# Will this change to a Trainium2 kernel pass its check?

The kernel runs 3 model parts in a row (stable3, qwenmoe, mobilellm) on the 8 cores of one Trainium2 chip. It is written with Tile and Bass and kept as a source tree under src/, which a build step joins into one file. The check builds it, runs it in the instruction-level simulator with the race detector on, and compares the outputs with a reference. The source before the change passes.

## The change

~~~diff
--- a/src/common/consts.py
+++ b/src/common/consts.py
@@ -1,7 +1,7 @@
 import ml_dtypes
 import numpy as np
 from src.common.norms import EPS
-from src.common.types import CORES
+from src.common.types import BF16, CORES, F32
 OWN = 12
 def tables():
     p = np.arange(128)
@@ -11,6 +11,14 @@
 def picks():
     t, i, core = np.arange(8 * OWN)[None, :, None], np.arange(OWN)[None, None, :], np.arange(CORES)[:, None, None]
     return t == OWN * (core // 2) + i
+def buffers(a, extra):
+    a.add("consts", (128, sum(t.shape[1] for t in (tables() | extra).values())), BF16, "start", "end")
+    a.add("picks", (8 * OWN, OWN), BF16, "start", "end")
+    a.add("ones", (128, 128), BF16, "start", "end")
+    a.add("ones32", (128, 128), F32, "start", "q_gate_up")
+    a.add("one", (128, 1), F32, "start", "end")
+    a.add("eps", (128, 1), F32, "start", "end")
+    a.bank("warm_ps", (128, 512), F32, 3)
 class Consts:
     def __init__(self, k, extra):
         self.k, self.at = k, {}
--- a/src/common/exchange.py
+++ b/src/common/exchange.py
@@ -1,6 +1,6 @@
 from src.common.types import EVERY_CORE
 class Exchange:
-    def __init__(self, k, out, stream=None):
+    def __init__(self, k, out, stream):
         self.k, self.out = k, out
         self.block = k.tc.collective(replica_groups=EVERY_CORE, shared_outs=[out], sems=1, stream=stream)
         self.cc = self.block.__enter__()
--- a/src/common/gains.py
+++ b/src/common/gains.py
@@ -1,4 +1,4 @@
-from src.common.types import BF16
+from src.common.types import BF16, F32
 VECTORS = [("stable3_g_m", 20, 5), ("stable3_b_m", 20, 5), ("qwenmoe_g_m", 16, 16), ("mobilellm_g_a", 9, 3), ("mobilellm_g_m", 9, 3)]
 COLUMNS = sum(n for _, n, _ in VECTORS)
 def load(k):
@@ -21,6 +21,8 @@
         at += n
     raise KeyError(name)
 def buffers(a):
+    a.add("gains", (128, COLUMNS), F32, "s_norm", "end")
+    a.bank("gains_ps", (128, COLUMNS), F32, 5)
     for name, n, step in VECTORS:
         a.add(f"raw_{name}", (n // step, 128 * step), BF16, "start", "s_norm")
 
--- a/src/mobilellm/finish.py
+++ b/src/mobilellm/finish.py
@@ -5,7 +5,7 @@
     parts = k.buf("m_parts")
     exchange.send(k.buf("m_part")[:], lambda r: parts[:, r, :, :])
 def run(k):
-    keep_warm(k, 5)
+    keep_warm(k, 2)
     with Section(k, "m_finish") as s:
         nc, own, parts, yT, y = k.nc, k.buf("m_part"), k.buf("m_parts"), k.buf("m_yT"), k.buf("m_y")
         ps = k.bank("m_y_ps")
--- a/src/mobilellm/mlp.py
+++ b/src/mobilellm/mlp.py
@@ -6,12 +6,12 @@
 from src.common.types import ACT
 from src.common.views import steps
 from src.mobilellm.config import BATCH, FC, HALVES, K, SEQS, STEP, WIDTH
-def run(k):
+def run(k, meanwhile):
     with Section(k, "m_mlp", banks=(2, 3, 4, 5, 6, 7)) as s:
         x = [k.bank(f"m_x3_ps{i}") for i, (lo, hi) in enumerate(HALVES)]
         summed = add_pairs(k, s, x)
         h_done, sq_done = norm(k, s, x, summed)
-        down(k, s, products(k, s, h_done, sq_done))
+        down(k, s, products(k, s, h_done, sq_done, meanwhile))
 def add_pairs(k, s, x):
     zs, done = k.buf("m_zs"), []
     for ps, (lo, hi) in zip(x, HALVES):
@@ -33,7 +33,7 @@
     for ps, (lo, hi) in zip(x, HALVES):
         s.mark("act", nc.scalar.copy(x3[:, lo:hi, :], ps[:]))
     return h_done, sq_done
-def products(k, s, h_done, sq_done):
+def products(k, s, h_done, sq_done, meanwhile):
     nc, h, t, r, sq = k.nc, k.buf("m_h"), k.buf("m_t"), k.buf("m_r3"), k.buf("m_sq3")
     ss, ready = k.bank("m_ss3_ps"), {}
     ps = {name: k.bank(f"m_{name}_ps") for name, bank in (("gate", 7), ("up", 4))}
@@ -47,6 +47,7 @@
                 total = s.mark("pe", accumulate(k, ss[:], [(k.const.ones[:], sq[:, j, :]) for j in range(K)]))
         ready[name] = s.mark("pe", mm)
         s.free(w, ready[name])
+    meanwhile(s)
     s.wait("dve", total)
     s.wait("dve", inverse_root_by_steps(k, s, r[:, 0, :], ss[:], WIDTH, r[:, 1, :], r[:, 2, :]))
     factor = r[:, 0, :].unsqueeze(1).to_broadcast([128, FC, BATCH])
--- a/src/mobilellm/plan.py
+++ b/src/mobilellm/plan.py
@@ -79,6 +79,6 @@
     views = (lambda t: t[0:E, 0:GROUP, :], lambda t: t[E : 2 * E, 0:GROUP, :], lambda t: t[0:E, GROUP:, :])
     return [Load("m_wo", (128, CHUNKS, WIDTH), BF16, [(view, w[h]) for h, view in enumerate(views)])]
 SHAPES = {"gate": (128, K, HIDDEN), "up": (128, K, HIDDEN), "down": (128, FC, WIDTH)}
-def mlp(k, names):
-    return [Load(f"m_w{n}", SHAPES[n], BF16, [(by_step, rows(k, f"w_{n}"))]) for n in names]
+def mlp(k):
+    return [Load(f"m_w{n}", SHAPES[n], BF16, [(by_step, rows(k, f"w_{n}"))]) for n in SHAPES]
 
--- a/src/qwenmoe/plan.py
+++ b/src/qwenmoe/plan.py
@@ -15,7 +15,7 @@
         a.add(f"q_gate{i}", (128, len(PARTS), TOKENS), F32, "q_gate_up", "q_gate_up")
         a.add(f"q_sg{i}", (128, len(PARTS), TOKENS), F32, "q_gate_up", "q_gate_up")
         a.add(f"q_up{i}", (128, len(PARTS), TOKENS), F32, "q_gate_up", "q_gate_up")
-    a.add("q_hidT", (128, len(CHUNKS), TOKENS), BF16, "q_gate_up", "m_out")
+    a.add("q_hidT", (128, len(CHUNKS), TOKENS), BF16, "q_gate_up", "m_mlp")
     a.add("q_twice", (128, len(CHUNKS), TOKENS), BF16, "q_gate_up", "q_down")
     a.add("q_part", (TOKENS, PASS_ON), BF16, "q_down", "q_hand")
     a.add("q_recv", (TOKENS, PASS_ON), BF16, "start", "q_hand")
--- a/src/schedule.py
+++ b/src/schedule.py
@@ -18,29 +18,20 @@
 import src.stable3.norm as s_norm
 import src.stable3.plan as s_plan
 from src.common.arena import Arena
-from src.common.consts import Consts
 from src.common.exchange import Spread
-from src.common import gains, norms
+from src.common import consts, gains, norms
 from src.common.kernel import Kernel
 from src.common.stream import Stream
 from src.common.to_first import Gather
-from src.common.types import BF16, ENGINE, F32
+from src.common.types import ENGINE
 STAGES = ["start", "s_norm", "s_gate_up", "s_down", "s_hand", "q_norm", "q_gate_up", "q_down", "q_hand", "m_attn", "m_out", "m_mlp", "m_finish", "end"]
 RING = 136 * 1024
 LIMIT = 207 * 1024
 ORDERED = {ENGINE.PE, ENGINE.Activation, ENGINE.DVE, ENGINE.Pool, ENGINE.SP}
 def plan():
     a = Arena(STAGES, RING, LIMIT)
-    a.add("consts", (128, 128 + 12 + 128 + 512 + 12 + 256), BF16, "start", "end")
-    a.add("picks", (96, 12), BF16, "start", "end")
-    a.add("ones32", (128, 128), F32, "start", "q_gate_up")
-    a.add("one", (128, 1), F32, "start", "end")
-    a.add("eps", (128, 1), F32, "start", "end")
+    consts.buffers(a, m_tables.tables())
     gains.buffers(a)
-    a.bank("gains_ps", (128, gains.COLUMNS), F32, 5)
-    a.bank("warm_ps", (128, 512), F32, 3)
-    a.add("gains", (128, gains.COLUMNS), F32, "s_norm", "end")
-    a.add("ones", (128, 128), BF16, "start", "end")
     s_plan.buffers(a)
     q_plan.buffers(a)
     m_plan.buffers(a)
@@ -50,69 +41,67 @@
     k = Kernel(tc, ins, outs, plan())
     with tc.tile_pool(name="sbuf", bufs=1) as k.sbuf, tc.psum_pool(name="psum", bufs=1) as k.psum, tc.manual_schedule(engines=ORDERED):
         k.stream = Stream(k, 0, RING)
-        load = k.stream.load
-        s_norm.load(k)
-        k.pid = k.nc.gpsimd.partition_id()
-        gains.load(k)
-        k.const = Consts(k, m_tables.tables())
-        load(s_plan.gate_up(k))
-        q_enter.load(k)
-        s_hand.load(k)
-        m_enter.load(k)
-        parts = Spread(k, k.buf("s_recv")[0:96, :])
-        norms.use_roots(k)
-        s_norm.run(k)
-        gains.run(k)
-        s_norm.transpose(k)
-        q_enter.gates(k)
-        s_gate_up.run(k)
-        norms.use_roots(k)
-        load(s_plan.down(k))
-        s_down.run(k)
-        s_hand.scatter(k, parts)
-        rows = Spread(k, k.buf("q_y0")[:], stream="second")
-        load(m_plan.cache(k, "k"))
-        load(q_plan.gate_up(k, 0) + q_plan.gate_up(k, 1))
-        s_hand.spread(k, rows)
-        m_cache.run(k)
-        parts = Spread(k, k.buf("q_recv")[:])
-        m_enter.rotation(k)
-        q_norm.run(k)
-        q_gate_up.run(k, 0)
-        q_gate_up.run(k, 1)
-        for x in (2, 3):
-            load(q_plan.gate_up(k, x))
-            q_gate_up.run(k, x)
-        load(q_plan.down(k, "down", 0, 1152))
-        norms.use_roots(k)
-        q_down.first(k)
-        load(m_plan.qk(k))
-        q_hand.send(k, parts)
-        halves = Spread(k, k.buf("m_zs")[:], stream="second")
-        m_enter.clear(k)
-        load(m_plan.cache(k, "v"))
-        load(m_plan.v(k))
-        load(m_plan.out(k))
-        q_down.Rest(k, 0).run()
-        q_down.Rest(k, 1).run()
-        third = q_down.Rest(k, 2)
-        m_attention.run(k, q_hand.hand_over(k, m_config.STEP), third.products)
-        load(m_plan.mlp(k, ("gate", "up")))
-        load(q_plan.down(k, "late", 1152, 2048))
-        load(m_plan.mlp(k, ("down",)))
-        s_hand.store(k, k.buf("q_y0"))
-        m_attention.send(k, halves)
-        rest = Spread(k, k.buf("q_recv2")[:], stream="rows")
-        third.copy_out()
-        q_down.Rest(k, 3).run()
-        q_down.Rest(k, 4).run()
-        q_hand.scatter_rows(k, rest)
-        last = Gather(k, k.buf("m_parts")[:])
-        m_mlp.run(k)
-        m_finish.send(k, last)
-        rest = Gather(k, k.buf("q_y1")[:], stream="rows")
-        q_hand.rows(k)
-        q_hand.send_rows(k, rest)
-        m_finish.run(k)
-        q_hand.store(k)
+        begin(k)
+        stable3(k)
+        parts = qwenmoe(k)
+        mobilellm(k, parts)
+def begin(k):
+    s_norm.load(k)
+    k.pid = k.nc.gpsimd.partition_id()
+    gains.load(k)
+    k.const = consts.Consts(k, m_tables.tables())
+    k.stream.load(s_plan.gate_up(k))
+    q_enter.load(k)
+    s_hand.load(k)
+    m_enter.load(k)
+def stable3(k):
+    sums = Spread(k, k.buf("s_recv")[0:96, :], "sums")
+    norms.use_roots(k)
+    s_norm.run(k)
+    gains.run(k)
+    s_norm.transpose(k)
+    q_enter.gates(k)
+    s_gate_up.run(k)
+    norms.use_roots(k)
+    k.stream.load(s_plan.down(k))
+    s_down.run(k)
+    s_hand.scatter(k, sums)
+    rows = Spread(k, k.buf("q_y0")[:], "rows")
+    k.stream.load(m_plan.cache(k, "k") + q_plan.gate_up(k, 0) + q_plan.gate_up(k, 1))
+    s_hand.spread(k, rows)
+    m_cache.run(k)
+    m_enter.rotation(k)
+def qwenmoe(k):
+    sums = Spread(k, k.buf("q_recv")[:], "sums")
+    q_norm.run(k)
+    for x in range(4):
+        k.stream.load(q_plan.gate_up(k, x) if x > 1 else [])
+        q_gate_up.run(k, x)
+    k.stream.load(q_plan.down(k, "down", 0, 1152))
+    norms.use_roots(k)
+    q_down.first(k)
+    k.stream.load(m_plan.qk(k))
+    q_hand.send(k, sums)
+    return [q_down.Rest(k, n) for n in range(5)]
+def mobilellm(k, rest):
+    halves = Spread(k, k.buf("m_zs")[:], "rows")
+    m_enter.clear(k)
+    k.stream.load(m_plan.cache(k, "v") + m_plan.v(k) + m_plan.out(k))
+    rest[0].run()
+    rest[1].run()
+    m_attention.run(k, q_hand.hand_over(k, m_config.STEP), rest[2].products)
+    k.stream.load(q_plan.down(k, "late", 1152, 2048) + m_plan.mlp(k))
+    s_hand.store(k, k.buf("q_y0"))
+    m_attention.send(k, halves)
+    parts = Gather(k, k.buf("m_parts")[:], "sums")
+    rest[2].copy_out()
+    rest[3].run()
+    m_mlp.run(k, rest[4].products)
+    m_finish.send(k, parts)
+    rest[4].copy_out()
+    q_hand.scatter_rows(k, Spread(k, k.buf("q_recv2")[:], "output"))
+    q_hand.rows(k)
+    q_hand.send_rows(k, Gather(k, k.buf("q_y1")[:], "output"))
+    m_finish.run(k)
+    q_hand.store(k)
 
~~~

## Review

The diff ends q_hidT at m_mlp instead of m_out, while rest[4].products now runs inside m_mlp and rest[4].copy_out after it. Which lines of src/ place, write or read q_hidT and the other q_ tiles of the down stage, and which banks do they name?

~~~text
$ grep -rnE 'q_hidT|q_twice|q_rest|q_recv2|q_y1|q_y0|q_late|q_down|a\.bank\(|"late"' src
src/qwenmoe/down.py:10:        twice, part = k.buf("q_twice"), k.buf("q_part")
src/qwenmoe/down.py:28:        k, hidT = self.k, self.k.buf("q_hidT")
src/qwenmoe/down.py:29:        self.tile = k.bank(f"q_rest_ps{self.n}")
src/qwenmoe/down.py:36:        s.mark(self.lane, self.k.evac(self.k.buf("q_rest")[:, self.to : self.to + self.width], self.k.touch(self.tile)[:], self.lane))
src/qwenmoe/down.py:38:        with Section(self.k, f"q_rest{self.n}") as s:
src/qwenmoe/down.py:41:        with Section(self.k, f"q_rest{self.n}_out") as s:
src/qwenmoe/norm.py:8:    turn.run(k, "q_xT", k.buf("q_y0"), K, STEP, columns(k, "qwenmoe_g_m"))
src/qwenmoe/norm.py:10:    nc, y0, sq, stat, r = k.nc, k.buf("q_y0"), k.buf("q_sq"), k.buf("q_stat"), k.buf("q_r")
src/qwenmoe/config.py:13:SPANS = [("down", n * 384, n * 384, 384) for n in range(3)] + [("late", n * 448, 1152 + n * 448, 448) for n in range(2)]
src/qwenmoe/hand_over.py:9:    y0, recv, n = k.buf("q_y0"), k.buf("q_recv"), PASS_ON // 128
src/qwenmoe/hand_over.py:17:    exchange.send(k.buf("q_rest")[:], "R (S i) c -> S (R i) c")
src/qwenmoe/hand_over.py:20:        x1, recv, own, read = k.buf("s_own"), k.buf("q_recv2"), k.buf("q_own"), {}
src/qwenmoe/hand_over.py:29:    y1 = k.buf("q_y1")
src/qwenmoe/hand_over.py:33:    k.nc.sync.dma_start(k.outs[1][OWN:, :], k.buf("q_y1")[OWN:, :])
src/qwenmoe/plan.py:8:    a.add("q_y0", (TOKENS, 2560), BF16, "s_hand", "end")
src/qwenmoe/plan.py:18:    a.add("q_hidT", (128, len(CHUNKS), TOKENS), BF16, "q_gate_up", "m_out")
src/qwenmoe/plan.py:19:    a.add("q_twice", (128, len(CHUNKS), TOKENS), BF16, "q_gate_up", "q_down")
src/qwenmoe/plan.py:20:    a.add("q_part", (TOKENS, PASS_ON), BF16, "q_down", "q_hand")
src/qwenmoe/plan.py:22:    a.add("q_rest", (TOKENS, WIDTH), BF16, "q_hand", "m_finish")
src/qwenmoe/plan.py:23:    a.add("q_recv2", (TOKENS, WIDTH), BF16, "m_out", "m_finish")
src/qwenmoe/plan.py:25:    a.add("q_y1", (TOKENS, WIDTH), BF16, "q_hand", "end")
src/qwenmoe/plan.py:26:    a.bank("q_r_ps", (128, TOKENS), F32, 4)
src/qwenmoe/plan.py:27:    a.bank("q_gates_ps", (128, EXPERTS, TOKENS), F32, 5)
src/qwenmoe/plan.py:29:        a.bank(f"q_{name}_ps", (128, len(PARTS), TOKENS), F32, i, 2 + i, i, 2 + i)
src/qwenmoe/plan.py:30:    a.bank("q_first_ps", (TOKENS, BANK), F32, 5, 6, 7)
src/qwenmoe/plan.py:32:        a.bank(f"q_rest_ps{n}", (TOKENS, span[3]), F32, bank)
src/qwenmoe/plan.py:33:    a.bank("q_sum_ps", (128, PASS_ON // 128, 12), F32, 0)
src/qwenmoe/plan.py:34:    a.bank("q_row_ps", (OWN, 512), F32, 0, 1, 0, 1, 0)
src/qwenmoe/gate_up.py:10:        hidT, twice = (k.buf(name)[:, x * n : (x + 1) * n, :] for name in ("q_hidT", "q_twice"))
src/qwenmoe/gate_up.py:35:        s.free(k.buf("q_hidT"), hid, copied)
src/qwenmoe/gate_up.py:36:        s.free(k.buf("q_twice"), copied)
src/stable3/hand_over.py:8:    own, y0, width = k.buf("s_own"), k.buf("q_y0"), SPLIT // PIECES
src/stable3/plan.py:18:        a.bank(f"s_{name}_ps", (128, 5, TOKENS), F32, 2 * i, 2 * i + 1)
src/stable3/plan.py:19:    a.bank("s_down_ps", (TOKENS, BANK), F32, 3, 4, 5, 6, 7)
src/stable3/plan.py:20:    a.bank("s_row_ps", (128, SPLIT // PIECES), F32, 0, 1, 2, 3)
src/mobilellm/plan.py:40:    a.bank("m_angle_ps", (128, 2), F32, 5)
src/mobilellm/plan.py:41:    a.bank("m_cache_ps", (128, UNITS // 2, 2, S4), BF16, 6, 7, 6, 7)
src/mobilellm/plan.py:42:    a.bank("m_ss_ps", (128, SEQS), F32, 5)
src/mobilellm/plan.py:43:    a.bank("m_qk_ps", (128, len(HEAD_PAIRS), SEQS), F32, 6)
src/mobilellm/plan.py:44:    a.bank("m_turn_ps", (128, HEADS + KV, SEQS), F32, 5)
(72 lines in all)
~~~

The grep placed q_rest_ps{n} at src/qwenmoe/plan.py:32, its bank taken from a list not printed there, and its use at src/qwenmoe/down.py:28-41; the m_ banks begin at src/mobilellm/plan.py:40. Which banks and arena stages does src/mobilellm/plan.py give the tiles of m_mlp and m_finish?

~~~text
$ cat -n src/mobilellm/plan.py | sed -n '1,80p'
1	from src.common.stream import Load
2	from src.common.types import BF16, F32
3	from src.mobilellm.config import BATCH, CHUNKS, E, FC, GROUP, HALVES, HEAD_PAIRS, HEADS, HIDDEN, J, K, KV, ROWS, S4, S8, SEQS, SPAN, STEP, UNITS, WIDTH
4	def buffers(a):
5	    a.add("m_angle16", (1, 2, 128), BF16, "start", "s_hand")
6	    a.add("m_angle", (128, 2), F32, "s_hand", "s_hand")
7	    a.add("m_turn", (128, 2, 128), BF16, "s_hand", "m_attn")
8	    a.add("m_turn32", (128, 2, 128), F32, "s_hand", "s_hand")
9	    a.add("m_qb", (128, UNITS, 128), BF16, "start", "m_attn")
10	    a.add("m_kT", (128, UNITS, SPAN + 1), BF16, "s_hand", "m_attn")
11	    a.add("m_xg", (128, K, SEQS), BF16, "m_attn", "m_attn")
12	    a.add("m_sq", (128, K, SEQS), BF16, "m_attn", "m_attn")
13	    a.add("m_half", (128, K, SEQS), F32, "m_attn", "m_out")
14	    a.add("m_r", (128, SEQS), F32, "m_attn", "m_attn")
15	    a.add("m_rv", (SEQS, 1), F32, "m_attn", "m_attn")
16	    a.add("m_qk", (128, len(HEAD_PAIRS), SEQS), BF16, "m_attn", "m_attn")
17	    a.add("m_v", (SEQS, KV, 2, E), BF16, "m_attn", "m_attn")
18	    a.add("m_stat", (128, 2), F32, "m_attn", "m_attn")
19	    a.add("m_e", (128, SPAN), F32, "m_attn", "m_attn")
20	    a.add("m_p", (128, J, 2, S4), BF16, "start", "m_attn")
21	    a.add("m_pn", (128, SEQS), BF16, "start", "m_attn")
22	    a.add("m_pT", (S8, J, ROWS), BF16, "m_attn", "m_attn")
23	    a.add("m_pnT", (SEQS, ROWS), BF16, "m_attn", "m_attn")
24	    a.add("m_mix", (128, SEQS * HEADS), BF16, "m_attn", "m_attn")
25	    a.add("m_mixT", (128, CHUNKS, SEQS), BF16, "m_attn", "m_out")
26	    a.add("m_z", (128, K, SEQS), BF16, "m_attn", "m_out")
27	    a.add("m_zs", (128, 8, K, SEQS), BF16, "start", "m_mlp")
28	    a.add("m_h", (128, K, BATCH), BF16, "m_mlp", "m_mlp")
29	    a.add("m_sq3", (128, K, BATCH), BF16, "m_mlp", "m_mlp")
30	    a.add("m_x3", (128, K, BATCH), F32, "m_mlp", "m_finish")
31	    a.add("m_r3", (128, 3, BATCH), F32, "m_mlp", "m_mlp")
32	    a.add("m_t", (128, 3, FC, BATCH), F32, "m_mlp", "m_mlp")
33	    a.add("m_hidT", (128, FC, BATCH), BF16, "m_mlp", "m_mlp")
34	    a.add("m_part", (128, K, BATCH), BF16, "m_mlp", "m_finish")
35	    a.add("m_parts", (128, 8, K, BATCH), BF16, "q_hand", "m_finish")
36	    a.add("m_yT", (128, K, BATCH), BF16, "m_finish", "m_finish")
37	    a.add("m_y", (BATCH, WIDTH), BF16, "m_finish", "m_finish")
38	    banks(a)
39	def banks(a):
40	    a.bank("m_angle_ps", (128, 2), F32, 5)
41	    a.bank("m_cache_ps", (128, UNITS // 2, 2, S4), BF16, 6, 7, 6, 7)
42	    a.bank("m_ss_ps", (128, SEQS), F32, 5)
43	    a.bank("m_qk_ps", (128, len(HEAD_PAIRS), SEQS), F32, 6)
44	    a.bank("m_turn_ps", (128, HEADS + KV, SEQS), F32, 5)
45	    a.bank("m_rv_ps", (SEQS, 1), F32, 2)
46	    a.bank("m_v_ps", (SEQS, KV * E), F32, 6)
47	    a.bank("m_scores_ps", (128, SPAN), F32, 4)
48	    a.bank("m_pT_ps", (S8, J // 2, ROWS), BF16, 5, 7)
49	    a.bank("m_pnT_ps", (SEQS, ROWS), BF16, 3)
50	    a.bank("m_mix_ps", (128, 2, SEQS, HEADS), F32, 4)
51	    a.bank("m_fold_ps", (128, CHUNKS, SEQS), F32, 7)
52	    a.bank("m_out_ps", (128, K, SEQS), F32, 5)
53	    for i, (lo, hi) in enumerate(HALVES):
54	        a.bank(f"m_x3_ps{i}", (128, hi - lo, BATCH), F32, 5 + i)
55	        a.bank(f"m_down_ps{i}", (128, hi - lo, BATCH), F32, 3 + i)
56	    a.bank("m_ss3_ps", (128, BATCH), F32, 2)
57	    a.bank("m_gate_ps", (128, FC, BATCH), F32, 7)
58	    a.bank("m_up_ps", (128, FC, BATCH), F32, 4)
59	    a.bank("m_y_ps", (128, K, BATCH), F32, 4)
60	    a.bank("m_rows_ps", (BATCH, 128, STEP), F32, 5, 6, 7)
61	def cache(k, name):
62	    src = k.ins[f"mobilellm_{name}_past"][:, :, :, :].rearrange("b h (s j) e -> s (b h) (j e)", j=J)
63	    pieces = []
64	    for u in range(0, UNITS, UNITS // 2):
65	        for w in range(2):
66	            view = lambda t, w=w, u=u: t[w * S4 : (w + 1) * S4, u : u + UNITS // 2, :]
67	            pieces.append((view, src[:, w * UNITS + u : w * UNITS + u + UNITS // 2, :]))
68	    return [Load(f"m_{name}raw", (S8, UNITS, J * E), BF16, pieces)]
69	def rows(k, name):
70	    return k.ins[f"mobilellm_{name}"][:, :].rearrange("(s p r) f -> p s r f", p=128, r=STEP)
71	def by_step(t):
72	    return t[:].rearrange("p (s r) f -> p s r f", r=STEP)
73	def qk(k):
74	    return [Load(f"m_w{n}", (128, K, heads * E), BF16, [(by_step, rows(k, f"w_{n}"))]) for n, heads in (("q", HEADS), ("k", KV))]
75	def v(k):
76	    return [Load("m_wv", (128, K, KV * E), BF16, [(by_step, rows(k, "w_v"))])]
77	def out(k):
78	    w = k.ins["mobilellm_w_o"][:, :].rearrange("(h g e) d -> h e g d", h=KV, g=GROUP)
79	    views = (lambda t: t[0:E, 0:GROUP, :], lambda t: t[E : 2 * E, 0:GROUP, :], lambda t: t[0:E, GROUP:, :])
80	    return [Load("m_wo", (128, CHUNKS, WIDTH), BF16, [(view, w[h]) for h, view in enumerate(views)])]
~~~

Of the printed lines, src/qwenmoe/down.py:28-41 uses q_hidT and q_rest_ps{n} without its control flow shown. Which order of waits, frees and marks do products, copy_out and run give each Rest, and which engine lane evacuates the bank?

~~~text
$ cat -n src/qwenmoe/down.py | sed -n '1,60p'
1	from src.common.section import Section
2	from src.qwenmoe.config import BANK, CHUNKS, PARTS, PASS_ON, SPANS
3	LAST = len(CHUNKS) - 1
4	def rows(c):
5	    return PARTS[CHUNKS[c][1]][1]
6	def weights(k, name, c):
7	    return k.stream["q_{}{}_{}".format(name, *CHUNKS[c])]
8	def first(k):
9	    with Section(k, "q_first") as s:
10	        twice, part = k.buf("q_twice"), k.buf("q_part")
11	        banks = [k.bank(f"q_first_ps{n}") for n in range(PASS_ON // BANK)]
12	        ready = []
13	        for c in range(LAST + 1):
14	            w = weights(k, "down", c)
15	            for n, ps in enumerate(banks):
16	                mm = k.nc.tensor.matmul(ps[:], twice[0 : rows(c), c, :], w[:, n * BANK : (n + 1) * BANK], start=c == 0, stop=c == LAST)
17	                ready += [s.mark("pe", mm)] if c == LAST else []
18	        for n, ps in enumerate(banks):
19	            lane = ("dve", "act")[n % 2]
20	            s.wait(lane, ready[n])
21	            s.mark(lane, k.evac(part[:, n * BANK : (n + 1) * BANK], ps[:], lane))
22	class Rest:
23	    def __init__(self, k, n):
24	        self.k, self.n = k, n
25	        self.name, self.at, self.to, self.width = SPANS[n]
26	        self.lane, self.tile = ("dve", "act")[n % 2], None
27	    def products(self, s):
28	        k, hidT = self.k, self.k.buf("q_hidT")
29	        self.tile = k.bank(f"q_rest_ps{self.n}")
30	        for c in range(LAST + 1):
31	            w = weights(k, self.name, c)[:, self.at : self.at + self.width]
32	            mm = k.nc.tensor.matmul(self.tile[:], hidT[0 : rows(c), c, :], w, start=c == 0, stop=c == LAST)
33	        return s.mark("pe", mm)
34	    def out(self, s, *marks):
35	        s.wait(self.lane, *marks)
36	        s.mark(self.lane, self.k.evac(self.k.buf("q_rest")[:, self.to : self.to + self.width], self.k.touch(self.tile)[:], self.lane))
37	    def run(self):
38	        with Section(self.k, f"q_rest{self.n}") as s:
39	            self.out(s, self.products(s))
40	    def copy_out(self):
41	        with Section(self.k, f"q_rest{self.n}_out") as s:
42	            self.out(s)
~~~

The lanes are shown: SPANS n=4 evacuates on dve, and copy_out passes no mark. In src/mobilellm/plan.py the mlp banks are 2 to 7, with m_x3_ps0 at 5, m_gate_ps 7, m_up_ps 4. Open hazards: the q_rest_ps4 bank, q_hidT bytes, queue order of Rest 4. What banks does src/qwenmoe/plan.py:31 list?

~~~text
$ cat -n src/qwenmoe/plan.py | sed -n '1,60p'
1	from src.common import turn
2	from src.common.stream import Load
3	from src.common.types import BF16, F32
4	from src.qwenmoe.config import BANK, BLOCK, BLOCKS, CHUNKS, EXPERTS, K, LOADS, OWN, PARTS, PASS_ON, SPANS, STEP, TOKENS, WIDTH
5	def buffers(a):
6	    a.add("q_gates16", (TOKENS, EXPERTS), BF16, "start", "s_gate_up")
7	    a.add("q_gates", (128, EXPERTS, TOKENS), F32, "s_norm", "q_gate_up")
8	    a.add("q_y0", (TOKENS, 2560), BF16, "s_hand", "end")
9	    a.add("q_sq", (TOKENS, WIDTH), BF16, "q_norm", "q_gate_up")
10	    a.add("q_stat", (TOKENS, 4), F32, "q_norm", "q_gate_up")
11	    a.add("q_diagonal", (TOKENS, TOKENS), F32, "q_norm", "q_gate_up")
12	    a.add("q_r", (128, BLOCKS, TOKENS), F32, "q_norm", "q_gate_up")
13	    turn.buffers(a, "q_xT", K, TOKENS, "q_norm", "q_gate_up")
14	    for i in range(2):
15	        a.add(f"q_gate{i}", (128, len(PARTS), TOKENS), F32, "q_gate_up", "q_gate_up")
16	        a.add(f"q_sg{i}", (128, len(PARTS), TOKENS), F32, "q_gate_up", "q_gate_up")
17	        a.add(f"q_up{i}", (128, len(PARTS), TOKENS), F32, "q_gate_up", "q_gate_up")
18	    a.add("q_hidT", (128, len(CHUNKS), TOKENS), BF16, "q_gate_up", "m_out")
19	    a.add("q_twice", (128, len(CHUNKS), TOKENS), BF16, "q_gate_up", "q_down")
20	    a.add("q_part", (TOKENS, PASS_ON), BF16, "q_down", "q_hand")
21	    a.add("q_recv", (TOKENS, PASS_ON), BF16, "start", "q_hand")
22	    a.add("q_rest", (TOKENS, WIDTH), BF16, "q_hand", "m_finish")
23	    a.add("q_recv2", (TOKENS, WIDTH), BF16, "m_out", "m_finish")
24	    a.add("q_own", (OWN, WIDTH), BF16, "m_out", "end")
25	    a.add("q_y1", (TOKENS, WIDTH), BF16, "q_hand", "end")
26	    a.bank("q_r_ps", (128, TOKENS), F32, 4)
27	    a.bank("q_gates_ps", (128, EXPERTS, TOKENS), F32, 5)
28	    for i, name in enumerate(("gate", "up")):
29	        a.bank(f"q_{name}_ps", (128, len(PARTS), TOKENS), F32, i, 2 + i, i, 2 + i)
30	    a.bank("q_first_ps", (TOKENS, BANK), F32, 5, 6, 7)
31	    for n, (bank, span) in enumerate(zip((0, 1, 1, 0, 1), SPANS)):
32	        a.bank(f"q_rest_ps{n}", (TOKENS, span[3]), F32, bank)
33	    a.bank("q_sum_ps", (128, PASS_ON // 128, 12), F32, 0)
34	    a.bank("q_row_ps", (OWN, 512), F32, 0, 1, 0, 1, 0)
35	def gate_up(k, x):
36	    out, n = [], K // LOADS[x]
37	    for name, shared in (("gate", "w_sg"), ("up", "w_su")):
38	        w = k.ins[f"qwenmoe_w_{name}"][x, :, :] if x < EXPERTS else k.ins[f"qwenmoe_{shared}"][:, :]
39	        w = w.rearrange("(p r) f -> p r f", r=STEP)
40	        for s in range(LOADS[x]):
41	            out.append(Load(f"q_{name}{x}_{s}", (128, n, BLOCK), BF16, [(lambda t: t[:], w[:, s * n : (s + 1) * n, :])]))
42	    return out
43	def down(k, name, lo, hi):
44	    out = []
45	    for x, part in CHUNKS:
46	        first, n = PARTS[part]
47	        src = k.ins["qwenmoe_w_down"][x, :, lo:hi] if x < EXPERTS else k.ins["qwenmoe_w_sd"][:, lo:hi]
48	        out.append(Load(f"q_{name}{x}_{part}", (n, hi - lo), BF16, [(lambda t: t[:], src[first : first + n, :])]))
49	    return out
~~~

Bank 1 goes to q_rest_ps1, 2 and 4, bank 0 to 0 and 3, and the m_mlp banks are 2 to 7. Which files and lines under src/common define the placement, the ring, the section waits and the collective streams (bank, touch, buf, free, load, Section, collective, stream)?

~~~text
$ grep -rnE '^class |^    def |^def |collective|sems=|stream=' src/common
src/common/to_first.py:5:def route(arm, sender):
src/common/to_first.py:8:class Gather(Exchange):
src/common/to_first.py:9:    def send(self, own, slot):
src/common/transpose.py:1:def to_columns(k, out, block, rows):
src/common/turn.py:7:def buffers(a, name, chunks, tokens, first, last):
src/common/turn.py:11:def chunk(k, name, j, chunks):
src/common/turn.py:14:def run(k, name, tile, chunks, step, gain, bias=None):
src/common/turn.py:29:def scaled(nc, lane, out, in_, g, b):
src/common/section.py:3:class Section:
src/common/section.py:4:    def __init__(self, k, name, banks=()):
src/common/section.py:7:    def __enter__(self):
src/common/section.py:13:    def view(self, n, shape, dtype):
src/common/section.py:20:    def mark(self, lane, inst):
src/common/section.py:24:    def wait(self, lane, *marks):
src/common/section.py:29:    def free(self, tile, *marks):
src/common/section.py:33:    def __exit__(self, *error):
src/common/arena.py:5:def per_partition(shape, dtype):
src/common/arena.py:10:class Arena:
src/common/arena.py:11:    def __init__(self, stages, base, limit):
src/common/arena.py:15:    def add(self, name, shape, dtype, first, last):
src/common/arena.py:21:    def bank(self, name, shape, dtype, *numbers):
src/common/arena.py:25:    def solve(self):
src/common/gains.py:4:def load(k):
src/common/gains.py:7:def run(k):
src/common/gains.py:16:def columns(k, name):
src/common/gains.py:23:def buffers(a):
src/common/stream.py:3:class Load:
src/common/stream.py:4:    def __init__(self, name, shape, dtype, pieces):
src/common/stream.py:6:class Stream:
src/common/stream.py:7:    def __init__(self, k, base, size):
src/common/stream.py:11:    def place(self, size):
src/common/stream.py:17:    def tile(self, one):
src/common/stream.py:20:    def load(self, loads):
src/common/stream.py:28:    def __getitem__(self, name):
src/common/rows.py:1:def columns(j, step):
src/common/consts.py:6:def tables():
src/common/consts.py:11:def picks():
src/common/consts.py:14:class Consts:
src/common/consts.py:15:    def __init__(self, k, extra):
src/common/consts.py:29:    def __getattr__(self, name):
(63 lines in all)
~~~

The grep gave src/common/section.py:3-33 as the Section with view, mark, wait and free. Rest.copy_out passes no mark to wait, so an evacuation on dve must be ordered after the matmul by something else. What do __enter__, mark, wait, free and __exit__ do?

~~~text
$ cat -n src/common/section.py | sed -n '1,50p'
1	from src.common.arena import BANK
2	from src.common.types import F32, LANES
3	class Section:
4	    def __init__(self, k, name, banks=()):
5	        self.k, self.name, self.numbers, self.banks = k, name, banks, {}
6	        self.counts, self.seen, self.done, self.freed = {}, {}, {}, set()
7	    def __enter__(self):
8	        self.k.touched, self.k.section = {}, self
9	        self.block = self.k.tc.tile_critical(name=self.name, done=self.done)
10	        self.block.__enter__()
11	        self.banks = {n: self.k.touch(self.k.psum.tile([128, 512], F32, name=f"{self.name}{n}", offset=n * BANK)) for n in self.numbers}
12	        return self
13	    def view(self, n, shape, dtype):
14	        view, size = self.banks[n][0 : shape[0], :], 1
15	        view = view.bitcast(dtype) if dtype != F32 else view
16	        for d in shape[1:]:
17	            size *= d
18	        names = "abcd"[: len(shape) - 1]
19	        return view[:, 0:size].rearrange(f"p ({' '.join(names)}) -> p {' '.join(names)}", **dict(zip(names, shape[1:])))
20	    def mark(self, lane, inst):
21	        inst.then_inc(self.k.lanes[lane], 1)
22	        self.counts[lane] = self.counts.get(lane, 0) + 1
23	        return lane, self.counts[lane]
24	    def wait(self, lane, *marks):
25	        for other, n in marks:
26	            if self.seen.get((lane, other), 0) < n:
27	                getattr(self.k.nc, LANES[lane]).wait_ge(self.k.lanes[other], n)
28	                self.seen[lane, other] = n
29	    def free(self, tile, *marks):
30	        self.freed.add(id(tile))
31	        for lane, n in marks:
32	            self.done.setdefault((self.k.lanes[lane], n), []).append(tile)
33	    def __exit__(self, *error):
34	        if not error[0]:
35	            for lane, n in self.counts.items():
36	                rest = [tile for tile in self.k.touched.values() if id(tile) not in self.freed]
37	                self.done.setdefault((self.k.lanes[lane], n), []).extend(rest)
38	        self.k.touched = self.k.section = None
39	        return self.block.__exit__(*error)
~~~

The section gives each touched tile that was not freed to the last count of each lane at exit, so copy_out leans on k.touch and on the tile of Rest 4 living past m_mlp. m_mlp owns banks 2 to 7 while q_rest_ps4 is bank 1. How does src/common/kernel.py make bank, buf and touch?

~~~text
$ cat -n src/common/kernel.py | sed -n '1,60p'
1	import concourse.bass as bass
2	from src.common.arena import BANK
3	from src.common.types import LANES
4	class Kernel:
5	    def __init__(self, tc, ins, outs, arena):
6	        self.tc, self.nc, self.ins, self.outs, self.arena = tc, tc.nc, ins, outs, arena
7	        self.sbuf = self.psum = self.const = self.stream = self.pid = None
8	        self.tiles, self.turn = {}, 0
9	        self.touched = self.section = None
10	        self.lanes = {lane: tc.alloc_semaphore(f"lane_{lane}") for lane in LANES}
11	        self.ds = bass.ds
12	    def touch(self, tile):
13	        if self.touched is not None:
14	            self.touched[id(tile)] = tile
15	        return tile
16	    def buf(self, name):
17	        if name not in self.tiles:
18	            shape, dtype, _, _ = self.arena.want[name]
19	            self.tiles[name] = self.sbuf.tile(list(shape), dtype, name=name, offset=self.arena.at[name])
20	        return self.touch(self.tiles[name])
21	    def bank(self, name):
22	        shape, dtype, bank = self.arena.psum[name]
23	        if self.section and bank in self.section.banks:
24	            return self.section.view(bank, shape, dtype)
25	        return self.touch(self.psum.tile(list(shape), dtype, name=name, offset=bank * BANK))
26	    def evac(self, out, in_, engine=None):
27	        self.turn += 1
28	        if (engine or ("dve", "act")[self.turn % 2]) == "dve":
29	            return self.nc.vector.tensor_copy(out, in_)
30	        return self.nc.scalar.copy(out, in_)
~~~

src/common/kernel.py:21-25 gives a bank outside the section's own list a fresh touched tile, so q_rest_ps4 in bank 1 is tracked past m_mlp. Late weights now precede gate and up, and stay held until m_mlp ends. How does src/common/stream.py place loads, and could m_wdown wait on a late slot?

~~~text
$ cat -n src/common/stream.py | sed -n '1,50p'
1	from src.common.arena import per_partition
2	IN_FLIGHT = 8
3	class Load:
4	    def __init__(self, name, shape, dtype, pieces):
5	        self.name, self.shape, self.dtype, self.pieces = name, shape, dtype, pieces
6	class Stream:
7	    def __init__(self, k, base, size):
8	        self.k, self.base, self.end, self.at = k, base, base + size, base
9	        self.tiles, self.count = {}, 0
10	        self.sems = [k.tc.alloc_semaphore(f"stream{i}") for i in range(IN_FLIGHT)]
11	    def place(self, size):
12	        size = -(-size // 32) * 32
13	        if self.at + size > self.end:
14	            self.at = self.base
15	        at, self.at = self.at, self.at + size
16	        return at
17	    def tile(self, one):
18	        at = self.place(per_partition(one.shape, one.dtype))
19	        return self.k.sbuf.tile(list(one.shape), one.dtype, name=one.name, offset=at)
20	    def load(self, loads):
21	        for one in loads:
22	            tile = self.tiles[one.name] = self.tile(one)
23	            sem = self.sems[self.count % IN_FLIGHT]
24	            self.count += 1
25	            with self.k.tc.tile_critical(name=f"load_{one.name}", done={(sem, 16 * len(one.pieces)): [tile]}):
26	                for view, src in one.pieces:
27	                    self.k.nc.sync.dma_start(view(tile), src).then_inc(sem, 16)
28	    def __getitem__(self, name):
29	        return self.k.touch(self.tiles[name])
~~~

src/common/stream.py:11-27 places loads one after another, wrapping only at the ring end, so m_wdown meets a late slot only if the loads between fill the ring, which is not yet shown for sizes. Next hazard from the diff: renamed streams, m_parts opened before q_recv2. How does src/common/exchange.py open, send and close a collective?

~~~text
$ cat -n src/common/exchange.py | sed -n '1,60p'
1	from src.common.types import EVERY_CORE
2	class Exchange:
3	    def __init__(self, k, out, stream=None):
4	        self.k, self.out = k, out
5	        self.block = k.tc.collective(replica_groups=EVERY_CORE, shared_outs=[out], sems=1, stream=stream)
6	        self.cc = self.block.__enter__()
7	        (self.sem,) = self.cc.sems
8	    def close(self):
9	        self.block.__exit__(None, None, None)
10	class Spread(Exchange):
11	    def send(self, in_, pattern):
12	        self.send_all([(self.out, in_)], pattern)
13	    def send_all(self, pieces, pattern):
14	        kind = "rearrange" if "S" in pattern.split("->")[0] else "repeat"
15	        n = sum(self.cc.remote_dma_broadcast_einops(out, in_, remote_sem=self.sem, **{kind: pattern}) for out, in_ in pieces)
16	        self.cc.wait_inc(self.sem, n, acquire=[self.out])
17	        self.close()
~~~

src/common/exchange.py:5 passes stream straight to tc.collective with one semaphore, so the diff maps None to sums, second to rows and rows to output. Do the library lines treat a None stream apart from a named one, and what orders two open collectives or their semaphores?

~~~text
$ grep -rnE stream lib/concourse
(library or docs, not printed)
~~~

The grep pointed to lib/concourse/bass.py:1300, 1456-1460 and 1724: barrier semaphores are kept by replica groups and stream, and on trn2 there are issue-order tokens for named streams. It did not settle None against a named stream. Which rule do the docs give for streams and collectives open at once?

~~~text
$ grep -rnE 'stream=|named stream|unnamed|`stream`|same stream|streams? .*collective|collective.* stream|issue.order' docs
(library or docs, not printed)
~~~

docs/trainium-docs/programming-models/02-tile.md:329 asks that a wait_inc be traced once the core has traced its own sends of the counted set, and ahead of the next collective that shares its replica groups and stream or is given the same semaphore; the diff's sums, rows and output each close before reopening. Open: q_hidT bytes beside m_sq3 and m_h in m_mlp. Is the last stage inclusive in src/common/arena.py, and how does solve place tiles?

~~~text
$ cat -n src/common/arena.py | sed -n '1,60p'
1	from src.common.types import SIZE
2	BANK = 2048
3	BANKS = 8
4	STEP = 32
5	def per_partition(shape, dtype):
6	    n = SIZE[dtype]
7	    for d in shape[1:]:
8	        n *= d
9	    return n
10	class Arena:
11	    def __init__(self, stages, base, limit):
12	        self.order = {name: i for i, name in enumerate(stages)}
13	        self.base, self.limit = base, limit
14	        self.want, self.at, self.psum = {}, {}, {}
15	    def add(self, name, shape, dtype, first, last):
16	        assert name not in self.want, name
17	        span = (self.order[first], self.order[last])
18	        assert span[0] <= span[1], name
19	        size = -(-per_partition(shape, dtype) // STEP) * STEP
20	        self.want[name] = (shape, dtype, span, size)
21	    def bank(self, name, shape, dtype, *numbers):
22	        assert per_partition(shape, dtype) <= BANK and all(0 <= n < BANKS for n in numbers), name
23	        for i, n in enumerate(numbers):
24	            self.psum[name if len(numbers) == 1 else f"{name}{i}"] = (shape, dtype, n)
25	    def solve(self):
26	        placed = []
27	        for name, (_, _, span, size) in sorted(self.want.items(), key=lambda x: (-x[1][3], x[1][2])):
28	            busy = sorted((lo, hi) for lo, hi, s in placed if s[0] <= span[1] and span[0] <= s[1])
29	            at = self.base
30	            for lo, hi in busy:
31	                if at + size <= lo:
32	                    break
33	                at = max(at, hi)
34	            assert at + size <= self.limit, f"{name}: {at + size} bytes of {self.limit}"
35	            self.at[name] = at
36	            placed.append((at, at + size, span))
37	        return max(hi for _, hi, _ in placed)
~~~

src/common/arena.py:27-28 makes the last stage inclusive, so q_hidT with its end at m_mlp shares no bytes with tiles of m_mlp; this closes that hazard. Still open are total arena size, the unread m_mlp and to_first bodies, and library handling of a None stream. What does the check report?

## Verdict

1. The change moves the products of Rest 4 into m_mlp and its copy after m_finish.send, renames streams, merges loads and moves buffer declarations.
2. The risk that weighs most is q_hidT. Before, it ended at m_out and Rest 4 read it before m_mlp. Now src/qwenmoe/down.py:28-32 reads it inside m_mlp, beside m_h and m_sq3 (src/mobilellm/plan.py:28-29). The diff ends it at m_mlp, and src/common/arena.py:28 compares spans inclusively, so their bytes are disjoint.
3. Bank: q_rest_ps4 is bank 1 (src/qwenmoe/plan.py:31), outside banks 2 to 7 of m_mlp. src/common/kernel.py:25 makes it a touched tile; src/common/section.py:35-37 hands it to the last counts of m_mlp. copy_out touches it again, so Tile likely orders the copy after the matmuls.
4. Lane counts: section.mark counts the extra PE increment, so later marks stay in step.
5. Ring: late now precedes gate, up and down. src/common/stream.py:11-16 places them one after another in 136 KiB; their sum was not worked out, but likely stays well below it, so m_wdown likely waits on no late tile.
6. Collectives: sums, rows and output each send and close before the next of that stream in the diff. The None stream's treatment and to_first.py stay open, weighed as likely harmless.
7. Arena overflow from one longer stage is open, likely absent.

Forecast: passes.

## The check

~~~text
tile_stack_stable3_qwenmoe_mobilellm.py: 43 modules, 1285 lines
Relative error of output 0 in the simulator: 3.004e-03
Relative error of output 1 in the simulator: 4.413e-03
Relative error of output 2 in the simulator: 5.823e-03
1 passed
~~~

## What the pass rests on

The check passed, leaving arena overlap, library order and unread bodies without a shown cause. The end stage of q_hidT is the candidate, since src/common/arena.py:28 keeps it clear of m_mlp tiles only through it. Which constants give the byte sizes of q_hidT and the m_mlp tiles?

~~~text
$ grep -rnE '^[A-Z_0-9]+(, [A-Z_0-9]+)* = ' src
src/main.py:2:ALL = ("core_a", "core_b", "hbm")
src/main.py:3:PAIRS = ("core_a", "core_b")
src/qwenmoe/down.py:3:LAST = len(CHUNKS) - 1
src/qwenmoe/norm.py:6:HALF = WIDTH // 2
src/qwenmoe/config.py:1:TOKENS = 96
src/qwenmoe/config.py:2:WIDTH = 2048
src/qwenmoe/config.py:3:EXPERTS = 3
src/qwenmoe/config.py:4:BLOCK = 352
src/qwenmoe/config.py:5:BLOCKS = EXPERTS + 1
src/qwenmoe/config.py:6:K = WIDTH // 128
src/qwenmoe/config.py:7:STEP = 16
src/qwenmoe/config.py:8:LOADS = (1, 1, 1, 1)
src/qwenmoe/config.py:9:PARTS = [(0, 112), (112, 112), (224, 128)]
src/qwenmoe/config.py:10:CHUNKS = [(x, part) for x in range(BLOCKS) for part in range(len(PARTS))]
src/qwenmoe/config.py:11:PASS_ON = 1152
src/qwenmoe/config.py:12:BANK = 384
src/qwenmoe/config.py:13:SPANS = [("down", n * 384, n * 384, 384) for n in range(3)] + [("late", n * 448, 1152 + n * 448, 448) for n in range(2)]
src/qwenmoe/config.py:14:OWN = 12
src/qwenmoe/hand_over.py:5:ROW_SPANS = [(0, 512, 0), (512, 1024, 0), (1024, SPLIT, 0), (SPLIT, 1792, UPPER), (1792, WIDTH, UPPER)]
src/stable3/norm.py:6:PARTS = 5
src/stable3/config.py:1:TOKENS = 96
src/stable3/config.py:2:WIDTH = 2560
src/stable3/config.py:3:HIDDEN = 864
src/stable3/config.py:4:K = WIDTH // 128
src/stable3/config.py:5:STEP = 5
src/stable3/config.py:6:CHUNKS = [(0, 128), (128, 128), (256, 128), (384, 128), (512, 112), (624, 112), (736, 128)]
src/stable3/config.py:7:PASS_ON = 2048
src/stable3/config.py:8:BANK = 512
src/stable3/config.py:9:BANKS = WIDTH // BANK
src/stable3/config.py:10:OWN = 12
src/stable3/config.py:11:SPLIT = WIDTH // 2
src/stable3/config.py:12:UPPER = 64
src/stable3/config.py:13:PIECES = 4
src/stable3/gate_up.py:5:PER_BANK = 5
src/stable3/gate_up.py:6:PARTS = ((0, PER_BANK), (PER_BANK, len(CHUNKS)))
src/mobilellm/config.py:1:BATCH = 48
src/mobilellm/config.py:2:WIDTH = 1152
src/mobilellm/config.py:3:K = WIDTH // 128
src/mobilellm/config.py:4:HALVES = ((0, 5), (5, K))
src/mobilellm/config.py:5:STEP = 3
(96 lines in all)
~~~

src/qwenmoe/config.py:1-10 gives q_hidT 12 chunks of 96 tokens in BF16, so 2304 bytes, and BATCH 48 with K 9 gives m_h and m_sq3 864 bytes each. Which arena entries do src/stable3 and the other files add, so that placement can be followed?

~~~text
$ grep -rnE 'a\.add\((f?"(s_|raw|gain|\{|x)|name|f"\{)|turn\.buffers' src
src/qwenmoe/plan.py:13:    turn.buffers(a, "q_xT", K, TOKENS, "q_norm", "q_gate_up")
src/stable3/plan.py:6:    a.add("s_x", (TOKENS, WIDTH), BF16, "start", "s_norm")
src/stable3/plan.py:7:    a.add("s_c", (TOKENS, WIDTH), BF16, "s_norm", "s_norm")
src/stable3/plan.py:8:    a.add("s_stats", (TOKENS, 5, 6), F32, "s_norm", "s_norm")
src/stable3/plan.py:9:    a.add("s_mean", (TOKENS, 2), F32, "s_norm", "s_norm")
src/stable3/plan.py:10:    a.add("s_root", (TOKENS, 2), F32, "s_norm", "s_norm")
src/stable3/plan.py:11:    turn.buffers(a, "s_hT", K, TOKENS, "s_norm", "s_gate_up")
src/stable3/plan.py:12:    a.add("s_sg", (128, len(CHUNKS), TOKENS), F32, "s_gate_up", "s_gate_up")
src/stable3/plan.py:13:    a.add("s_hidT", (128, len(CHUNKS), TOKENS), BF16, "s_gate_up", "s_down")
src/stable3/plan.py:14:    a.add("s_part", (TOKENS, WIDTH), BF16, "s_down", "s_hand")
src/stable3/plan.py:15:    a.add("s_recv", (128, WIDTH), BF16, "start", "s_hand")
src/stable3/plan.py:16:    a.add("s_own", (128, SPLIT), BF16, "s_hand", "end")
src/common/turn.py:9:        a.add(f"{name}{i}", (128, chunks // BANKS, tokens), BF16, first, last)
src/common/gains.py:24:    a.add("gains", (128, COLUMNS), F32, "s_norm", "end")
src/common/gains.py:27:        a.add(f"raw_{name}", (n // step, 128 * step), BF16, "start", "s_norm")
~~~

The grep listed src/stable3/plan.py:6-16 and gains with their stages, and src/common/turn.py:9 for the turned tiles. The sizes of the m_attn tiles still lack their constants. What do the remaining lines of src/mobilellm/config.py set for SEQS, UNITS, SPAN, HIDDEN and FC?

~~~text
$ cat -n src/mobilellm/config.py | sed -n '1,40p'
1	BATCH = 48
2	WIDTH = 1152
3	K = WIDTH // 128
4	HALVES = ((0, 5), (5, K))
5	STEP = 3
6	SEQS = 12
7	HALF = SEQS // 2
8	KV = 3
9	GROUP = 3
10	HEADS = KV * GROUP
11	E = 64
12	PAST = 192
13	HIDDEN = 384
14	FC = HIDDEN // 128
15	SCALE = 0.125
16	CACHES = SEQS * KV
17	UNITS = CACHES // 2
18	ROW = 64
19	ROWS = ROW + HALF * HEADS
20	S4, J = 48, 4
21	S8 = 2 * S4
22	SPAN = PAST + 1
23	CHUNKS = 6
24	HEAD_PAIRS = [("q", 0), ("q", 128), ("q", 256), ("q", 384), ("q", 448), ("k", 0), ("k", 64)]
25	TURNS = [(0, 0, 4, 0, 2), (1, 0, 4, 1, 2), (1, 4, 1, 8, 1), (0, 5, 1, 9, 1), (1, 5, 2, 10, 1)]
~~~

src/mobilellm/config.py:6-14 gives SEQS 12 and FC 3, so the placement order can be followed: q_hidT lands at 13920 to 16224 bytes above the arena's base, and m_x3 and m_sq3 would fall on it if its span ended at m_out. How does Tile treat a new tile over bytes of one that is still read later?

~~~text
$ grep -rnE 'waiting for tile slot|potentially conflicting|overlapping tile|overlap.*(release|offset)|after (it was |being )?released|use after release|released tile|offset=.*(overlap|wait)|tile.*at an? (explicit )?offset' lib/concourse
(library or docs, not printed)
~~~

The grep did not settle the case of a reader after the new tile. What do the lines of docs/trainium-docs/programming-models/02-tile.md say on release, offset and tile slots in that case?

~~~text
$ grep -rnE 'release|offset=|deadlock|slot' docs/trainium-docs/programming-models/02-tile.md
(library or docs, not printed)
~~~

The docs page says of tiles placed by offset that the first write is held back until the tiles written before on those bytes are used for the last time; of a manual_schedule region it says that the compile stops with a deadlock when an instruction needs a pool slot which nothing but a later instruction of the same engine frees. Whether one section holding both uses counts so was not shown. What happens when the span of q_hidT ends at m_out?

The end stage m_mlp of q_hidT at src/qwenmoe/plan.py:18 keeps its 2304 bytes apart from m_mlp tiles, by the inclusive span test at src/common/arena.py:28. With m_out, m_x3 and m_sq3 likely land on those bytes. One section m_mlp then writes them before Rest.products reads q_hidT at src/qwenmoe/down.py:32. The slot of m_x3 should wait for the release of q_hidT, which comes only after that same section, so Tile's scheduler should stop at a cycle.

~~~diff
--- a/src/qwenmoe/plan.py
+++ b/src/qwenmoe/plan.py
@@ -15,7 +15,7 @@
         a.add(f"q_gate{i}", (128, len(PARTS), TOKENS), F32, "q_gate_up", "q_gate_up")
         a.add(f"q_sg{i}", (128, len(PARTS), TOKENS), F32, "q_gate_up", "q_gate_up")
         a.add(f"q_up{i}", (128, len(PARTS), TOKENS), F32, "q_gate_up", "q_gate_up")
-    a.add("q_hidT", (128, len(CHUNKS), TOKENS), BF16, "q_gate_up", "m_mlp")
+    a.add("q_hidT", (128, len(CHUNKS), TOKENS), BF16, "q_gate_up", "m_out")
     a.add("q_twice", (128, len(CHUNKS), TOKENS), BF16, "q_gate_up", "q_down")
     a.add("q_part", (TOKENS, PASS_ON), BF16, "q_down", "q_hand")
     a.add("q_recv", (TOKENS, PASS_ON), BF16, "start", "q_hand")
~~~

Deadlock at the build: Tile's scheduler likely reports a tile slot, for m_x3 or m_sq3, that waits for the release of q_hidT inside the section m_mlp, and the simulator does not start.

~~~text
tile_stack_stable3_qwenmoe_mobilellm.py: 43 modules, 1285 lines
E   concourse.bass_interp.DeadlockException: Deadlock detected!
E   Tile m_sq3_2076 (needed by I-3303, InstRemoteWaitInc from src/common/section.py:10) is waiting for a slot of tag 'offset=154912 bytes=864 bufs=1 align_bytes=32' of pool 'sbuf' (bufs=1); live tiles on the bytes of that tag's free slots: q_hidT_919.
E   If tiles on the same bytes must be live at the same time, give one of them other bytes, for example with offset= or a larger ring window.
Core 0 deadlocked waiting for tile slot m_sq3_2076 (space=SB, bytes=110592, tag=Some("offset=154912 bytes=864 bufs=1 align_bytes=32_sbuf_95")) in I-3303
(cores stuck: [0]; every core's waits and its program are in check.log)
1 failed
~~~

## Why

The diff moves Rest 4's products into section m_mlp, where src/qwenmoe/down.py:28-32 reads q_hidT, and ends that tile's span at m_mlp in src/qwenmoe/plan.py:18. The span test in src/common/arena.py:28 counts the last stage, so q_hidT shares no bytes with m_sq3; the change passed. Restoring m_out as the end, with nothing else altered, made Tile's scheduler stop at the build: m_sq3 waited for a slot on bytes where q_hidT was live. That run bears out the span; it does not isolate bank 1, the renamed streams, the ring order or copy_out.

In these runs the kernel held where q_hidT ended at m_out and was last read before m_mlp, or ended at m_mlp and was read inside it, and failed where it ended at m_out but was read inside m_mlp.

Read before the verdict: src/mobilellm/plan.py:1-80, src/qwenmoe/down.py:1-60, src/qwenmoe/plan.py:1-60, src/common/section.py:1-50, src/common/kernel.py:1-60, src/common/stream.py:1-50, src/common/exchange.py:1-60, src/common/arena.py:1-60.
